# Will this change to a Trainium2 kernel pass its check?

The kernel runs 4 model parts in a row (deberta, fastc, griffin, zamba) on the 8 cores of one Trainium2 chip. It is written with Tile and Bass and kept as a source tree under src/, which a build step joins into one file. The check builds it, runs it in the instruction-level simulator with the race detector on, and compares the outputs with a reference. The source before the change passes.

## The change

~~~diff
--- a/src/common/heads.py
+++ b/src/common/heads.py
@@ -13,7 +13,7 @@
         m, at = h // 2, E * (h % 2)
         for half in range(2):
             r = slice(4 * half, 4 * half + 4)
-            mm = nc.tensor.matmul(psum(h)[:, r, :], lhsT=qT[at : at + E, m, :], rhs=keys[at : at + E, m, r, :], start=True, stop=True)
+            mm = nc.tensor.matmul(psum(h)[:, r, :], lhsT=qT[at : at + E, m, :], rhs=keys[at : at + E, r, m, :], start=True, stop=True)
         mm.then_inc(k.scored, 1)
     def maximum(h):
         top = st[0:T, h : h + 1]
--- a/src/deberta/plan.py
+++ b/src/deberta/plan.py
@@ -1,7 +1,7 @@
 from src.common.arena import BF, F32, GA, GB, LAST, WORK
 from src.deberta.config import C, D, FF, OWN, T
 def place(k):
-    k.place_all(GA, [("keys", (128, C, 8, OWN), BF), ("values", (128, C, D), BF)])
+    k.place_all(GA, [("keys", (128, 8, C, OWN), BF), ("values", (128, C, D), BF)])
     k.place_all(GB, [(f"pos{j}", (128, 3, D), BF) for j in range(4)] + [(n, (1, D), BF) for n in ("row_bo", "row_bdown", "row_gm", "row_bm")])
     k.place_all(LAST, [("stat", (128, 64), F32), ("y0", (128, D), BF), ("vrows", (128, 128), BF), ("vrows1", (128, 128), BF), ("vrows2", (128, 128), BF)])
     end = k.place_all(WORK, OWN_TENSORS)
--- a/src/fastc/plan.py
+++ b/src/fastc/plan.py
@@ -3,7 +3,7 @@
 def place(k):
     k.place_all(LAST + 2560, [("rope", (128, 4, T), F32), ("rot", (128, 128), BF), ("fropein", (128, 2, 32), BF), ("frope4", (128, 2, 4, 32), BF)])
     k.place("f_rows", (128, 2, D), BF, LAST + 5248)
-    k.place_all(GB, [("f_keys", (128, C, 8, OWN), BF), ("f_values", (128, BLOCKS, D), BF), ("f_diag", (128, TAPS * C, 128), BF)])
+    k.place_all(GB, [("f_keys", (128, 8, C, OWN), BF), ("f_values", (128, BLOCKS, D), BF), ("f_diag", (128, TAPS * C, 128), BF)])
     k.place("y1", (128, D), BF, LAST + 256)
     end = k.place_all(WORK, OWN_TENSORS)
     assert end <= LAST, end - WORK
--- a/src/griffin/inproj.py
+++ b/src/griffin/inproj.py
@@ -3,6 +3,7 @@
 from src.griffin.load import column, in_views
 ALU = mybir.AluOpType
 ACT = mybir.ActivationFunctionType
+PIECES = (((0, 2, 0, PART), (2, 1, 0, 64)), ((2, 1, 64, PART), (3, 2, 0, PART), (5, 1, 0, 32)))
 BANKS = ((0, 1, 4, 5, 2), (3, 6, 7, 4, 5))
 def begin(k, n):
     p, a, v, g = n
@@ -11,10 +12,14 @@
     k.nc.tensor.wait_ge(k.pool, g + 2)
     return p, a, v, g + 2
 def project(k, w, bank, count, t):
-    ps = k.bank(bank)[0:count, 0:M]
-    for c in range(4):
-        h = k["g_h"][:, c, :, :].rearrange("p r t -> p (r t)")[:, t * M : t * M + M]
-        mm = k.nc.tensor.matmul(ps, lhsT=w[:, c, :], rhs=h, start=c == 0, stop=c == 3)
+    ps, at = k.bank(bank)[0:count, 0:M], 0
+    for core, some, lo, hi in PIECES[t]:
+        h = k["g_h"][:, core : core + some, :, lo:hi]
+        width = some * (hi - lo)
+        for c in range(4):
+            out = ps[:, at : at + width].rearrange("p (r t) -> p r t", r=some)
+            mm = k.nc.tensor.matmul(out, lhsT=w[:, c, :], rhs=h[:, :, c, :], start=c == 0, stop=c == 3)
+        at += width
     mm.then_inc(k.pe, 1)
     return ps
 def branches(k, n, t, ws, done):
--- a/src/griffin/plan.py
+++ b/src/griffin/plan.py
@@ -2,7 +2,7 @@
 from src.griffin.config import A, B, CH, FF, FIRST, GU, KC, M, N, PART, TAPS, UD
 def place(k):
     branches = lambda kind, t: [(f"g_{kind}a{t}", (128, 8, M), BF), (f"g_{kind}b{t}", (128, 2, M), BF)]
-    k.place_all(GA, [("g_h", (128, 4, 8, PART), BF), *branches("s", 0), *branches("s", 1), ("g_x1", (128, 8, PART), BF)])
+    k.place_all(GA, [("g_h", (128, 8, 4, PART), BF), *branches("s", 0), *branches("s", 1), ("g_x1", (128, 8, PART), BF)])
     k.place_all(GB, [*branches("u", 0), *branches("u", 1)])
     k.place_all(GB, [t for i in range(2) for t in ((f"g_x2{i}", (128, 8, M), BF), (f"g_ss8{i}", (8, M), F32))])
     k.place_all(GB + 10240, [(f"g_hid0{m}", (128, 8, M), BF) for m in range(3)])
--- a/src/schedule.py
+++ b/src/schedule.py
@@ -65,7 +65,7 @@
         n = d_qkv.values(k, n, ws, done)
         f_load.load_small(k, done)
         close(k, done, n, "ident twice rev ones ones32 half cols0 stat x16 xT qT vrows vrows2 w0 w1 w2 banks0 banks1 banks2 banks3")
-    gather(k, k["keys"][:], k["keys_own"][:], "R p m t -> S p m R t")
+    gather(k, k["keys"][:], k["keys_own"][:], "R p m t -> S p R m t")
     gather(k, k["values"][:], k["values_own"][0:96, :], "R (c i) f -> S (R i) c f", c=6)
     with section(k, "d_main") as done:
         nc.sync.wait_ge(k.scored, 1)
@@ -100,7 +100,7 @@
         names = " cols2 g_c g_diaga g_diagb z_heads z_headf z_eps z_skip z_tri z_diag ident twice ones half stat w0 w1 w2 w3 w4 w5"
         close(k, done, n, f_plan.FIRST_PART + names + " banks0 banks1 banks2 banks3")
     hold(k, past_deberta)
-    keys = send(k, k["f_keys"][:], k["f_keys_own"][:], "R p m t -> S p m R t")
+    keys = send(k, k["f_keys"][:], k["f_keys_own"][:], "R p m t -> S p R m t")
     values = send(k, k["f_values"][:], k["f_values_own"][0:96, :], "R (c i) f -> S (R i) c f", c=6)
     receive(k, keys)
     receive(k, values, hold=True)
@@ -131,7 +131,7 @@
         n = g_handover.prepare(k, n, done)
         names = " cols2 ident twice ones half stat w0 w2 w3 w7 w8 w9 w10 w11 banks0 banks1 banks2 banks3"
         close(k, done, n, f_plan.REST + names)
-    gather(k, k["g_h"][:], k["g_hs"][:], "R p c t -> S p c R t")
+    gather(k, k["g_h"][:], k["g_hs"][:], "R p c t -> S p R c t")
     scatter(k, k["g_x1"][:], k["g_xs"][:], "R p S t -> S p R t")
 def griffin(k, ws):
     nc, halves, start = k.nc, range(2), (0, 0, 0, 0)
@@ -141,6 +141,10 @@
         n = g_inproj.begin(k, n)
         for t in halves:
             n = g_inproj.branches(k, n, t, ws, done)
+        nc.sync.wait_ge(k.pe, 1)
+        z_loads = z_plan.loads(k)
+        for i in range(3, 5):
+            ws.load(28 + i, z_loads[i], done)
         close(k, done, n, "g_h g_upa g_upb g_diaga g_diagb g_sidea g_sideb w0 w5 w6 banks0 banks1 banks2 banks3")
         n = z_fold.fold_in(k, n, ws, (*z_fold.PG, *z_fold.DT))
         close(k, done, n, "cols2 w4 z_wdt")
@@ -151,10 +155,6 @@
         for t in halves:
             n = g_gates.gates(k, n if t else start, t, ws)
             n = g_gates.recur(k, n, t, done)
-        nc.sync.wait_ge(k.pe, 4)
-        z_loads = z_plan.loads(k)
-        for i in range(3, 5):
-            ws.load(28 + i, z_loads[i], done)
         names = " ".join(f"g_{x}{tile}{t}" for x in ("u", "uc") for tile in "ab" for t in halves)
         close(k, done, n, f"{names} {tiles('keep')} {tiles('ti')} {tiles('root')} {tiles('trail')} {tiles('side')} w1 g_c banks0 banks1 banks2")
     for t in halves:
@@ -174,24 +174,27 @@
             n = g_mlp.row_scales(k, n if t else start, t)
             for m in range(3):
                 n = g_mlp.hidden(k, n, t, m, ws, done)
-        nc.sync.wait_ge(k.pe, 8)
+        close(k, done, n, "g_x20 g_x21 g_ss80 g_ss81 g_rs0 g_rs1 g_gate g_gel g_c ones32 w2 w3 banks0 banks1 banks2 banks3")
+    hid = lambda t: [send(k, k[f"g_hid{t}{m}"][:], k[f"g_hid{t}{m}own"][:], "R p t -> S p R t") for m in range(3)]
+    for ticket in hid(0):
+        receive(k, ticket)
+    with section(k, "g_down0") as done:
+        n = g_mlp.down(k, start, 0, ws, done)
+        nc.scalar.preload_act_table_set("natural_log_exp_and_others")
+        close(k, done, n, "g_hid00 g_hid01 g_hid02 g_x2T0 ident w3 banks2 banks3")
+    receive(k, send(k, k["z_x"][:], k["y2T0"][:], "R p t -> S p R t"), hold=True)
+    for ticket in hid(1):
+        receive(k, ticket)
+    rows = lambda t: send(k, k["y2all"][256 * t : 256 * t + 256, :], k[f"y2rows{t}"][:], "R p j f -> S (j p) (R f)")
+    receive(k, rows(0))
+    gather(k, k["y1all"][:, :], k["y1"][4:100, :], "R p f -> S (R p) f")
+    return rows
+def zamba(k, ws, rows):
+    nc, z_loads = k.nc, z_plan.loads(k)
+    with section(k, "z_mix") as done:
+        nc.sync.wait_ge(k.pe, 1)
         for i in range(5, 7):
             ws.load(28 + i, z_loads[i], done)
-        close(k, done, n, "g_x20 g_x21 g_ss80 g_ss81 g_rs0 g_rs1 g_gate g_gel g_c ones32 w2 w3 banks0 banks1 banks2 banks3")
-    for t in halves:
-        for m in range(3):
-            gather(k, k[f"g_hid{t}{m}"][:], k[f"g_hid{t}{m}own"][:], "R p t -> S p R t")
-    with section(k, "g_down") as done:
-        for t in halves:
-            n = g_mlp.down(k, n if t else start, t, ws, done)
-        nc.scalar.preload_act_table_set("natural_log_exp_and_others")
-        names = " ".join(f"g_hid{t}{m}" for t in halves for m in range(3))
-        close(k, done, n, names + " g_x2T0 g_x2T1 ident w3 banks2 banks3")
-    receive(k, send(k, k["z_x"][:], k["y2T0"][:], "R p t -> S p R t"), hold=True)
-    return [send(k, k["y1all"][:, :], k["y1"][4:100, :], "R p f -> S (R p) f")] + [send(k, k["y2all"][256 * t : 256 * t + 256, :], k[f"y2rows{t}"][:], "R p j f -> S (j p) (R f)") for t in halves]
-def zamba(k, ws, rows):
-    with section(k, "z_mix") as done:
-        k.nc.sync.wait_ge(k.pe, 4)
         n = z_inproj.project(k, (0, 0, 0, 0), ws)
         n = z_ssd.mix(k, n, done)
         names = "z_x z_sq z_rs z_gate z_tmp z_up z_val z_put z_get z_link z_fade z_m z_ssown z_s z_diag z_tri z_skip z_headf z_eps z_wdt ones"
@@ -199,12 +202,16 @@
     for i in range(2):
         gather(k, k[f"z_v{i}"][:], k[f"z_own{i}"][:], "R p h t -> S p R h t")
     gather(k, k["z_ss"][:], k["z_ssown"][:], "R p i -> S p R i")
-    for ticket in rows:
-        receive(k, ticket)
     mine = k["y2all"][0:256, bass.ds((k.pid_sp % 4) * 256, 256)].rearrange("(j p) n -> p j n", p=128)
-    k.nc.sync.dma_start(out=k["z_res"][:], in_=mine)
-    for i in range(3):
-        store(k, i)
+    nc.sync.dma_start(out=k["z_res"][:], in_=mine)
+    for i in range(2):
+        store(k, i, slice(0, 768))
+    store(k, 2, slice(0, 256))
+    with section(k, "g_down1") as done:
+        n = g_mlp.down(k, (0, 0, 0, 0), 1, ws, done)
+        close(k, done, n, "g_hid10 g_hid11 g_hid12 g_x2T1 ident w3 banks2 banks3")
+    receive(k, rows(1))
+    store(k, 2, slice(256, 512))
     with section(k, "z_out") as done:
         n = z_fold.fold_out(k, (0, 0, 0, 0), ws)
         n = z_outproj.project(k, n, ws, done)
@@ -212,9 +219,9 @@
     for j in range(2):
         gather(k, k[f"y3all{j}"][:], k[f"y3{j}"][:], "R p n -> S p R n")
         out = k.outs[3][128 * j : 128 * j + 128, :].rearrange("p (r n) -> p r n", n=256)
-        (k.nc.sync, k.nc.scalar)[j].dma_start(out=out, in_=k[f"y3all{j}"][:])
-def store(k, i):
+        (nc.sync, nc.scalar)[j].dma_start(out=out, in_=k[f"y3all{j}"][:])
+def store(k, i, rows):
     half = k.outs[i].shape[1] // 2
     for f in (slice(0, half), slice(half, 2 * half)):
-        k.nc.sync.dma_start(out=k.outs[i][:, f], in_=k[f"y{i}all"][:, f])
+        k.nc.sync.dma_start(out=k.outs[i][rows, f], in_=k[f"y{i}all"][rows, f])
 
~~~

## Review

The diff moves z_loads, splits the g_down section into g_down0 and g_down1, and moves sends and receives in src/schedule.py, some later and some earlier. In the griffin and zamba part of src/schedule.py before the change, which sections, sends, receives and waits stand in what order around those hunks?

~~~text
$ cat -n src/schedule.py | sed -n '134,213p'
134	    gather(k, k["g_h"][:], k["g_hs"][:], "R p c t -> S p c R t")
135	    scatter(k, k["g_x1"][:], k["g_xs"][:], "R p S t -> S p R t")
136	def griffin(k, ws):
137	    nc, halves, start = k.nc, range(2), (0, 0, 0, 0)
138	    tiles = lambda x: " ".join(f"g_{x}{t}" for t in "ab")
139	    with section(k, "g_in") as done:
140	        n = z_fold.fold_in(k, start, ws, z_fold.U)
141	        n = g_inproj.begin(k, n)
142	        for t in halves:
143	            n = g_inproj.branches(k, n, t, ws, done)
144	        close(k, done, n, "g_h g_upa g_upb g_diaga g_diagb g_sidea g_sideb w0 w5 w6 banks0 banks1 banks2 banks3")
145	        n = z_fold.fold_in(k, n, ws, (*z_fold.PG, *z_fold.DT))
146	        close(k, done, n, "cols2 w4 z_wdt")
147	    for t in halves:
148	        gather(k, k[f"g_ub{t}"][:], k[f"g_ucb{t}"][0:32, :], "R (b i) t -> S (R i) b t", b=2)
149	        gather(k, k[f"g_ua{t}"][:], k[f"g_uca{t}"][:], "R p t -> S p R t")
150	    with section(k, "g_recur") as done:
151	        for t in halves:
152	            n = g_gates.gates(k, n if t else start, t, ws)
153	            n = g_gates.recur(k, n, t, done)
154	        nc.sync.wait_ge(k.pe, 4)
155	        z_loads = z_plan.loads(k)
156	        for i in range(3, 5):
157	            ws.load(28 + i, z_loads[i], done)
158	        names = " ".join(f"g_{x}{tile}{t}" for x in ("u", "uc") for tile in "ab" for t in halves)
159	        close(k, done, n, f"{names} {tiles('keep')} {tiles('ti')} {tiles('root')} {tiles('trail')} {tiles('side')} w1 g_c banks0 banks1 banks2")
160	    for t in halves:
161	        gather(k, k[f"g_sb{t}"][:], k[f"g_gsb{t}"][0:32, :], "R (b i) t -> S (R i) b t", b=2)
162	        gather(k, k[f"g_sa{t}"][:], k[f"g_gsa{t}"][:], "R p t -> S p R t")
163	    with section(k, "g_out") as done:
164	        for t in halves:
165	            n = g_outproj.project(k, n if t else start, t, ws, done)
166	        close(k, done, n, "g_sa0 g_sb0 g_sa1 g_sb1 g_x1 g_x2T0 g_x2T1 g_sq ones w0 banks0 banks3")
167	        n = z_fold.fold_in(k, n, ws, z_fold.Z)
168	        close(k, done, n, "cols2 w7 w8")
169	    for t in halves:
170	        gather(k, k[f"g_x2{t}"][:], k[f"g_x2b{t}"][:], "R p t -> S p R t")
171	        gather(k, k[f"g_ss8{t}"][:], k[f"g_ssrow{t}"][:], "R p t -> S (R p) t")
172	    with section(k, "g_mlp") as done:
173	        for t in halves:
174	            n = g_mlp.row_scales(k, n if t else start, t)
175	            for m in range(3):
176	                n = g_mlp.hidden(k, n, t, m, ws, done)
177	        nc.sync.wait_ge(k.pe, 8)
178	        for i in range(5, 7):
179	            ws.load(28 + i, z_loads[i], done)
180	        close(k, done, n, "g_x20 g_x21 g_ss80 g_ss81 g_rs0 g_rs1 g_gate g_gel g_c ones32 w2 w3 banks0 banks1 banks2 banks3")
181	    for t in halves:
182	        for m in range(3):
183	            gather(k, k[f"g_hid{t}{m}"][:], k[f"g_hid{t}{m}own"][:], "R p t -> S p R t")
184	    with section(k, "g_down") as done:
185	        for t in halves:
186	            n = g_mlp.down(k, n if t else start, t, ws, done)
187	        nc.scalar.preload_act_table_set("natural_log_exp_and_others")
188	        names = " ".join(f"g_hid{t}{m}" for t in halves for m in range(3))
189	        close(k, done, n, names + " g_x2T0 g_x2T1 ident w3 banks2 banks3")
190	    receive(k, send(k, k["z_x"][:], k["y2T0"][:], "R p t -> S p R t"), hold=True)
191	    return [send(k, k["y1all"][:, :], k["y1"][4:100, :], "R p f -> S (R p) f")] + [send(k, k["y2all"][256 * t : 256 * t + 256, :], k[f"y2rows{t}"][:], "R p j f -> S (j p) (R f)") for t in halves]
192	def zamba(k, ws, rows):
193	    with section(k, "z_mix") as done:
194	        k.nc.sync.wait_ge(k.pe, 4)
195	        n = z_inproj.project(k, (0, 0, 0, 0), ws)
196	        n = z_ssd.mix(k, n, done)
197	        names = "z_x z_sq z_rs z_gate z_tmp z_up z_val z_put z_get z_link z_fade z_m z_ssown z_s z_diag z_tri z_skip z_headf z_eps z_wdt ones"
198	        close(k, done, n, names + " w4 w5 w7 banks0 banks1 banks2 banks3")
199	    for i in range(2):
200	        gather(k, k[f"z_v{i}"][:], k[f"z_own{i}"][:], "R p h t -> S p R h t")
201	    gather(k, k["z_ss"][:], k["z_ssown"][:], "R p i -> S p R i")
202	    for ticket in rows:
203	        receive(k, ticket)
204	    mine = k["y2all"][0:256, bass.ds((k.pid_sp % 4) * 256, 256)].rearrange("(j p) n -> p j n", p=128)
205	    k.nc.sync.dma_start(out=k["z_res"][:], in_=mine)
206	    for i in range(3):
207	        store(k, i)
208	    with section(k, "z_out") as done:
209	        n = z_fold.fold_out(k, (0, 0, 0, 0), ws)
210	        n = z_outproj.project(k, n, ws, done)
211	        close(k, done, n, "z_v0 z_v1 z_ss z_s z_res half cols2 w9 w10 banks0 banks1")
212	    for j in range(2):
213	        gather(k, k[f"y3all{j}"][:], k[f"y3{j}"][:], "R p n -> S p R n")
~~~

The lines show g_down closing g_hid, g_x2T, ident, w3 and banks2/3 before z_mix; the change runs half 1 after z_mix, so g_hid1*, g_x2T1, w3 and ident must outlive z_mix. The diff edits src/griffin/plan.py: at which offsets does it place g_h, g_hid, g_x2T and y2rows, and what does it place on the same bytes?

~~~text
$ cat -n src/griffin/plan.py | sed -n '1,60p'
1	from src.common.arena import BF, F32, GA, GB, LAST, WORK
2	from src.griffin.config import A, B, CH, FF, FIRST, GU, KC, M, N, PART, TAPS, UD
3	def place(k):
4	    branches = lambda kind, t: [(f"g_{kind}a{t}", (128, 8, M), BF), (f"g_{kind}b{t}", (128, 2, M), BF)]
5	    k.place_all(GA, [("g_h", (128, 4, 8, PART), BF), *branches("s", 0), *branches("s", 1), ("g_x1", (128, 8, PART), BF)])
6	    k.place_all(GB, [*branches("u", 0), *branches("u", 1)])
7	    k.place_all(GB, [t for i in range(2) for t in ((f"g_x2{i}", (128, 8, M), BF), (f"g_ss8{i}", (8, M), F32))])
8	    k.place_all(GB + 10240, [(f"g_hid0{m}", (128, 8, M), BF) for m in range(3)])
9	    k.place_all(GA, [(f"g_hid1{m}", (128, 8, M), BF) for m in range(3)])
10	    top = k.place_all(WORK + 34304, [("g_diaga", (128, TAPS, A), BF), ("g_diagb", (128, TAPS, B), BF), ("g_hs", (128, 4, PART), BF), ("g_xs", (128, 8, PART), BF), ("g_c", (128, 16), F32)])
11	    assert top <= LAST, top - WORK
12	    end = k.place_all(WORK, OWN_TENSORS)
13	    assert end <= WORK + 31744, end - WORK
14	    k.place_all(LAST - 2048, [t for i in range(2) for t in ((f"y2T{i}", (128, M), BF), (f"y2rows{i}", (128, 2, 128), BF))])
15	HALVES = [t for i in range(2) for t in ((f"g_uca{i}", (128, M), BF), (f"g_ucb{i}", (128, M), BF), (f"g_gsa{i}", (128, M), BF), (f"g_gsb{i}", (128, M), BF))]
16	HALVES += [t for i in range(2) for t in ((f"g_x2T{i}", (128, M), F32), (f"g_x2b{i}", (128, M), BF), (f"g_ssrow{i}", (1, M), F32), (f"g_rs{i}", (128, M), F32))]
17	HALVES += [(f"g_hid{i}{m}own", (128, M), BF) for i in range(2) for m in range(3)]
18	OWN_TENSORS = [
19	    ("g_upa", (128, N + 4), BF),
20	    ("g_upb", (128, N + 4), BF),
21	    ("g_sidea", (128, N), BF),
22	    ("g_sideb", (128, N), BF),
23	    *[(f"g_{x}{t}", (128, M), F32) for x in ("keep", "ti", "root") for t in "ab"],
24	    ("g_traila", (128, N), F32),
25	    ("g_trailb", (128, N), F32),
26	    ("g_sq", (128, M), BF),
27	    ("g_gate", (128, M), F32),
28	    ("g_gel", (128, M), F32),
29	    *HALVES,
30	]
31	def channel_rows(at, w, pitch):
32	    by_core = w.rearrange("(r a) n -> r a n", a=CH)
33	    out = [("a", at, pitch, by_core[:, 0:A, :])]
34	    return out + [("b", at + (8 + i) * pitch, pitch, by_core[:, A + 16 * i : A + 16 * i + 16, :]) for i in range(2)]
35	def loads(ins):
36	    w = lambda n: ins["griffin_w_" + n][:, :]
37	    out = [[("", 0, A, w("u")[:, 0:A]), ("", 8 * A, A, w("y")[:, 0:A]), ("", 16 * A, 2 * B, w("u")[:, A:CH]), ("", 16 * A + B, 2 * B, w("y")[:, A:CH])]]
38	    r, i = w("r"), w("i")
39	    at = 2 * KC * A
40	    out += [channel_rows(0, r[:, 0:A], A) + channel_rows(KC * A, i[:, 0:A], A) + channel_rows(at, r[:, A:CH], 2 * B) + channel_rows(at + B, i[:, A:CH], 2 * B)]
41	    out[0] += channel_rows(AT_O, w("o"), 128)
42	    out += [[("", 0, FF, w("mgate")), ("", 8 * FF, FF, w("mup")[0:512, :])], [("", 0, FF, w("mup")[512:1024, :]), ("", 4 * FF, 128, w("mdown"))]]
43	    return out
44	AT_O = 16 * A + 16 * B
45	def part(ws, load, at, blocks, width):
46	    return ws.slots[(FIRST + load) % len(ws.slots)][:, at : at + blocks * width].rearrange("p (c n) -> p c n", n=width)
47	def gate(ws, c):
48	    return part(ws, GU, 0, 8, FF)[:, c, :]
49	def up(ws, c):
50	    return part(ws, GU, 8 * FF, 4, FF)[:, c, :] if c < 4 else part(ws, UD, 0, 4, FF)[:, c - 4, :]
~~~

Placement is shown: g_hid1* begins at GA, on the bytes of g_h, and y2T and y2rows lie from LAST-2048. g_hid1* must survive until g_down1, which writes y2T1 and y2rows1, so where do the place calls in src/ put the later tensors, in particular any that begins at GA, WORK or LAST?

~~~text
$ grep -rnE 'place\(|place_all\(|^(GA|GB|LAST|WORK|M|N|PART|FIRST|KC|A|B|CH|FF)\b|^[A-Z, ]+ = .*' src
src/main.py:3:CORES = ("core_a", "core_b", "hbm")
src/main.py:6:VECTORS = ("griffin_b_y", "griffin_b_u", "griffin_rate", "griffin_b_r", "griffin_b_i", "griffin_b_o", "zamba_dt_bias", "zamba_a_log", "zamba_skip")
src/griffin/gates.py:5:ALU = mybir.AluOpType
src/griffin/gates.py:6:ACT = mybir.ActivationFunctionType
src/griffin/gates.py:7:SIZES = (A, B)
src/griffin/handover.py:3:ALU = mybir.AluOpType
src/griffin/handover.py:4:ACT = mybir.ActivationFunctionType
src/griffin/handover.py:5:EDGE, T = 4, 104
src/griffin/config.py:1:N = 512
src/griffin/config.py:2:M = N // 2
src/griffin/config.py:3:D = 1024
src/griffin/config.py:4:A = 128
src/griffin/config.py:5:B = 32
src/griffin/config.py:6:CH = A + B
src/griffin/config.py:7:KC = 10
src/griffin/config.py:8:TAPS = 4
src/griffin/config.py:9:FF = 384
src/griffin/config.py:10:EPS = 1e-6
src/griffin/config.py:11:FIRST = 24
src/griffin/config.py:12:WUY, WRI, GU, UD = 0, 1, 2, 3
src/griffin/config.py:13:PART = 96
src/griffin/config.py:14:COLS = dict(g_a=0, g_m=8, b_y=16, b_u=17, rate=18, b_r=19, b_i=20, b_o=21, b_yb=22, b_ub=23, rateb=24, b_rb=25, b_ib=26, taps=27, tapsb=31)
src/griffin/inproj.py:4:ALU = mybir.AluOpType
src/griffin/inproj.py:5:ACT = mybir.ActivationFunctionType
src/griffin/inproj.py:6:BANKS = ((0, 1, 4, 5, 2), (3, 6, 7, 4, 5))
src/griffin/mlp.py:4:ALU = mybir.AluOpType
src/griffin/mlp.py:5:ACT = mybir.ActivationFunctionType
src/griffin/plan.py:3:def place(k):
src/griffin/plan.py:5:    k.place_all(GA, [("g_h", (128, 4, 8, PART), BF), *branches("s", 0), *branches("s", 1), ("g_x1", (128, 8, PART), BF)])
src/griffin/plan.py:6:    k.place_all(GB, [*branches("u", 0), *branches("u", 1)])
src/griffin/plan.py:7:    k.place_all(GB, [t for i in range(2) for t in ((f"g_x2{i}", (128, 8, M), BF), (f"g_ss8{i}", (8, M), F32))])
src/griffin/plan.py:8:    k.place_all(GB + 10240, [(f"g_hid0{m}", (128, 8, M), BF) for m in range(3)])
src/griffin/plan.py:9:    k.place_all(GA, [(f"g_hid1{m}", (128, 8, M), BF) for m in range(3)])
src/griffin/plan.py:10:    top = k.place_all(WORK + 34304, [("g_diaga", (128, TAPS, A), BF), ("g_diagb", (128, TAPS, B), BF), ("g_hs", (128, 4, PART), BF), ("g_xs", (128, 8, PART), BF), ("g_c", (128, 16), F32)])
src/griffin/plan.py:12:    end = k.place_all(WORK, OWN_TENSORS)
src/griffin/plan.py:14:    k.place_all(LAST - 2048, [t for i in range(2) for t in ((f"y2T{i}", (128, M), BF), (f"y2rows{i}", (128, 2, 128), BF))])
src/griffin/plan.py:15:HALVES = [t for i in range(2) for t in ((f"g_uca{i}", (128, M), BF), (f"g_ucb{i}", (128, M), BF), (f"g_gsa{i}", (128, M), BF), (f"g_gsb{i}", (128, M), BF))]
src/griffin/outproj.py:5:ALU = mybir.AluOpType
src/griffin/outproj.py:6:ACT = mybir.ActivationFunctionType
src/griffin/outproj.py:7:BANKS = ((6, 7), (0, 1))
(176 lines in all)
~~~

That pattern was too broad to reach the other place calls, though it gave M = 256, PART = 96 and the Griffin placement. The diff names z_plan in src/schedule.py: at which offsets does src/zamba/plan.py place tensors over Griffin's?

~~~text
$ grep -rnE '.*' src/zamba/plan.py
1:from concourse import bass
2:from src.common.arena import BF, F32, GA, GB, LAST, WORK
3:from src.zamba.config import CH, E, H, N, OWN, TAPS, TILES
4:def place(k):
5:    k.place_all(LAST + 5248 + 2048, [("z_wdt", (128, 16, H), BF), ("z_heads", (128, 3, H), BF)])
6:    k.place_all(GA + 12288, [("z_x", (128, 8, N), BF)])
7:    k.place_all(GB, [("z_v0", (128, 8, 2, N), BF), ("z_v1", (128, 8, 2, N), BF), ("z_ss", (128, 8, 2), F32)])
8:    k.place("y3all0", (128, 8, OWN), BF, GA + 12288)
9:    k.place("y3all1", (128, 8, OWN), BF, GB + 18432)
10:    k.place("z_diag", (128, TAPS * TILES, 128), BF, GA + 18432)
11:    k.place("z_tri", (128, 2, N), F32, WORK + 31744)
12:    k.place_all(WORK + 37952, [("z_skip", (128, H, E), BF), ("z_headf", (128, 3, H), F32), ("z_eps", (128, 2), F32)])
13:    end = k.place_all(WORK, OWN_TENSORS)
14:    assert end <= WORK + 28736, end - WORK
15:    k.place("z_m", (128, H, 384), BF, WORK)
16:OWN_TENSORS = [
17:    ("z_sq", (128, 8, N), BF),
18:    ("z_rs", (128, N), F32),
19:    ("z_gate", (128, H, N), BF),
20:    ("z_tmp", (128, H, N), F32),
21:    ("z_up", (128, TILES, N + 4), BF),
22:    ("z_val", (128, 2, CH), BF),
23:    ("z_put", (128, N), BF),
24:    ("z_get", (128, N), BF),
25:    ("z_link", (128, 384), F32),
26:    ("z_fade", (128, 2, 384), F32),
27:    ("z_own0", (128, 2, N), BF),
28:    ("z_own1", (128, 2, N), BF),
29:    ("z_ssown", (128, 2), F32),
30:    ("z_s", (128, 96), F32),
31:    ("y30", (128, OWN), BF),
32:    ("y31", (128, OWN), BF),
33:    ("z_res", (128, 2, OWN), BF),
34:]
35:def group_columns(pid):
36:    return 4096 + (pid // 4) * 128, 4352 + (pid // 4) * 128
37:def loads(k):
38:    w = lambda n: k.ins["zamba_w_" + n]
39:    pid = k.pid_sp
40:    out = [[("", i * 16 * 128, 128, w("u")[:, bass.ds(at, 128)]) for i, at in enumerate(group_columns(pid))]]
(43 lines in all)
~~~

Zamba places its own tensors from WORK, below the bound WORK + 28736, while g_x2T1 and g_hid1*own sit in Griffin's list from WORK too. Hazards to settle: whether g_x2T1 shares WORK bytes with Zamba's tiles, w3 slot reuse, pe counts, bank order, y2rows. What do Zamba's N, H, TILES, CH and OWN come to?

~~~text
$ grep -rnE '.*' src/zamba/config.py
1:N = 256
2:D = 2048
3:F = 1024
4:H = 4
5:E = 128
6:CH = H * E
7:TAPS = 4
8:OWN = 256
9:EPS = 1e-5
10:FIRST = 28
11:WPG, WU, WZ, WO = 0, 1, 3, 5
12:TILES = 6
13:COLS = dict(g_a=35, g_o=51, taps=83, put=99, get=103)
~~~

The WORK overlap depends on how the placer lays tensors out and what a shared byte makes it do; src/griffin/plan.py and src/zamba/plan.py import from src.common.arena. What do the lines of src/common/arena.py give for the base offsets, the alignment and the handling of overlapping tensors?

~~~text
$ grep -rnE '.*' src/common/arena.py
1:from concourse import mybir
2:BF = mybir.dt.bfloat16
3:F32 = mybir.dt.float32
4:U8 = mybir.dt.uint8
5:SLOT = 9216
6:SLOTS = 12
7:RING = 0
8:CONST = RING + SLOT * SLOTS
9:GA = CONST + 4096
10:GB = GA + 24576
11:WORK = GB + 24576
12:LAST = WORK + 41312
13:END = WORK + 48896
14:class Kit:
15:    def __init__(self, tc, ins, outs, stack):
16:        self.tc, self.nc, self.ins, self.outs = tc, tc.nc, ins, outs
17:        self.base = -(-self.nc.sbuf_base // 32) * 32
18:        stack.enter_context(self.nc.sbuf_tensor("arena", [128, END], U8))
19:        self.ps = [self.nc.alloc_psum_tensor(f"banks{i}", [128, 1024], F32) for i in range(4)]
20:        self.t = {f"banks{i}": ps for i, ps in enumerate(self.ps)}
21:        self.pe, self.act, self.dve, self.pool = (tc.alloc_semaphore("count_" + n) for n in ("pe", "act", "dve", "pool"))
22:        for name in ("scored", "topped", "exped", "turned", "copied0", "copied1", "mixed", "upped", "acted"):
23:            setattr(self, name, tc.alloc_semaphore(name))
24:        self.got = [tc.alloc_semaphore(f"got{i}") for i in range(8)]
25:    def place(self, name, shape, dtype, offset):
26:        size = 4 if dtype == F32 else 2
27:        width = size
28:        for n in shape[1:]:
29:            width *= n
30:        assert offset % 32 == 0 and offset + width <= END, (name, offset, width)
31:        self.t[name] = self.nc.alloc_sbuf_tensor_at(name, list(shape), dtype, offset=self.base + offset)
32:        return self.t[name]
33:    def place_all(self, start, table):
34:        for name, shape, dtype in table:
35:            self.place(name, shape, dtype, start)
36:            width = 4 if dtype == F32 else 2
37:            for n in shape[1:]:
38:                width *= n
39:            start += -(-width // 32) * 32
40:        return start
(46 lines in all)
~~~

The arena rounds each width up to 32. With M=256, N=512: g_x2T1 starts 24640 past WORK (4160+6144+4096+512+2048+4096+3584), ends 25664. Zamba puts z_res at 25568 (24544+512+512), so 96 bytes overlap, and y31 too. The diff calls g_mlp.down in g_down1 after the z_res load: does src/griffin/mlp.py read g_x2T1 there?

~~~text
$ cat -n src/griffin/mlp.py | sed -n '1,60p'
1	from concourse import mybir
2	from src.griffin.config import D, FF, M, UD
3	from src.griffin.plan import gate, part, up
4	ALU = mybir.AluOpType
5	ACT = mybir.ActivationFunctionType
6	def row_scales(k, n, t):
7	    p, a, v, g = n
8	    nc, rs, ps = k.nc, k[f"g_rs{t}"][:], k.bank(6 + t)[:, 0:M]
9	    nc.scalar.preload_act_table_set("natural_log_exp_and_others")
10	    nc.tensor.matmul(ps, lhsT=k["ones32"][0:8, :], rhs=k[f"g_ss8{t}"][:], start=True, stop=True).then_inc(k.pe, 1)
11	    nc.scalar.wait_ge(k.pe, p + 1)
12	    nc.scalar.activation(out=rs, in_=ps, func=ACT.Ln, scale=1.0 / D, bias=k["g_c"][:, 8:9]).then_inc(k.act, 1)
13	    nc.scalar.wait_ge(k.act, a + 1)
14	    nc.scalar.activation(out=rs, in_=rs, func=ACT.Exp, scale=-0.5).then_inc(k.act, 1)
15	    nc.scalar.preload_act_table(ACT.Gelu_apprx_tanh)
16	    nc.vector.wait_ge(k.act, a + 2)
17	    return p + 1, a + 2, v, g
18	def hidden(k, n, t, m, ws, done):
19	    p, a, v, g = n
20	    nc, at, rs = k.nc, 2 * m, k[f"g_rs{t}"][:]
21	    ps = [k.bank(at + j)[:, 0:M] for j in range(2)]
22	    if t:
23	        nc.tensor.wait_ge(k.dve, v - 6)
24	    for j, w in enumerate((gate, up)):
25	        for c in range(8):
26	            mm = nc.tensor.matmul(ps[j], lhsT=w(ws, c)[:, m * 128 : m * 128 + 128], rhs=k[f"g_x2{t}"][:, c, :], start=c == 0, stop=c == 7)
27	        mm.then_inc(k.pe, 1)
28	    nc.vector.wait_ge(k.pe, p + 1)
29	    nc.vector.wait_ge(k.dve, v)
30	    nc.vector.tensor_tensor(out=k["g_gate"][:], in0=ps[0], in1=rs, op=ALU.mult).then_inc(k.dve, 1)
31	    nc.scalar.wait_ge(k.dve, v + 1)
32	    nc.scalar.activation(out=k["g_gel"][:], in_=k["g_gate"][:], func=ACT.Gelu_apprx_tanh).then_inc(k.act, 1)
33	    nc.vector.wait_ge(k.act, a + 1)
34	    nc.vector.tensor_tensor(out=k["g_gate"][:], in0=k["g_gel"][:], in1=rs, op=ALU.mult).then_inc(k.dve, 1)
35	    nc.vector.wait_ge(k.dve, v + 2)
36	    nc.vector.wait_ge(k.pe, p + 2)
37	    own = k[f"g_hid{t}{m}own"][:]
38	    nc.vector.tensor_tensor(out=own, in0=k["g_gate"][:], in1=ps[1], op=ALU.mult).then_inc(k.dve, 1)
39	    done[(k.dve, v + 3)] = [own]
40	    return p + 2, a + 1, v + 3, g
41	def down(k, n, t, ws, done):
42	    p, a, v, g = n
43	    nc, w, ps = k.nc, part(ws, UD, 4 * FF, 24, 128), k.bank(6 + t)[:, 0:M]
44	    for m in range(3):
45	        for r in range(8):
46	            mm = nc.tensor.matmul(ps, lhsT=w[:, 3 * r + m, :], rhs=k[f"g_hid{t}{m}"][:, r, :], start=m == r == 0, stop=m == 2 and r == 7)
47	    mm.then_inc(k.pe, 1)
48	    y2T, rows = k[f"y2T{t}"], k.bank16(4 + t)[:, 0:M]
49	    nc.vector.wait_ge(k.pe, p + 1)
50	    nc.vector.tensor_tensor(out=y2T[:], in0=ps, in1=k[f"g_x2T{t}"][:], op=ALU.add).then_inc(k.dve, 1)
51	    nc.tensor.wait_ge(k.dve, v + 1)
52	    for j in range(2):
53	        mm = nc.tensor.transpose(rows[:, j * 128 : j * 128 + 128], y2T[:, j * 128 : j * 128 + 128], k["ident"][:])
54	    mm.then_inc(k.pe, 1)
55	    nc.scalar.wait_ge(k.pe, p + 2)
56	    nc.scalar.copy(out=k[f"y2rows{t}"][:], in_=rows.rearrange("p (j f) -> p j f", f=128)).then_inc(k.act, 1)
57	    done[(k.act, a + 1)] = [k[f"y2rows{t}"][:]]
58	    done.setdefault((k.dve, v + 1), []).append(y2T[:])
59	    done.setdefault((k.pe, p + 2), []).append(y2T[:])
60	    return p + 2, a + 1, v + 1, g
~~~

Line 50 of src/griffin/mlp.py adds g_x2T1 on nc.vector inside down, whose call for t = 1 now follows the nc.sync load of z_res; the two share WORK+25568 to 25664. Where are section, close, send, receive, gather and hold defined?

~~~text
$ grep -rnE 'def (section|close|send|receive|gather|scatter|hold|prefetch)\b|tile_critical|tile_release|add_dep|release|drain|barrier' src
src/common/section.py:3:def section(k, name):
src/common/section.py:5:    with k.tc.tile_critical(name=name, done=done):
src/common/section.py:7:def close(k, done, n, names):
src/common/exchange.py:12:def send(k, dst, src, pattern, **sizes):
src/common/exchange.py:15:def receive(k, ticket, hold=False):
src/common/exchange.py:18:def signal(k, release):
src/common/exchange.py:20:    return sem, k.cc.remote_sem_update_broadcast(sem, release=[t[:] for t in release]).ins.remote_sem_inc()
src/common/exchange.py:21:def hold(k, ticket):
src/common/exchange.py:23:def gather(k, dst, src, pattern, **sizes):
src/common/exchange.py:25:def scatter(k, dst, src, pattern):
~~~

The result gives section and close in src/common/section.py lines 3 and 7, and send, receive and hold in src/common/exchange.py. To decide whether g_x2T1 and z_res are ordered or merely overwritten: how does section declare the tensors it reads and writes, and what does close do with its names?

~~~text
$ cat -n src/common/section.py | sed -n '1,40p'
1	from contextlib import contextmanager
2	@contextmanager
3	def section(k, name):
4	    done = {}
5	    with k.tc.tile_critical(name=name, done=done):
6	        yield done
7	def close(k, done, n, names):
8	    tensors = [k[name] for name in names.split()]
9	    for sem, count in zip((k.pe, k.act, k.dve, k.pool), n):
10	        if count:
11	            done.setdefault((sem, count), []).extend(t[:] for t in tensors)
~~~

The load of z_res stands between receives and outside any section. What do the lines of src/common/exchange.py emit for send and receive, and what does hold do?

~~~text
$ grep -rnE '.*' src/common/exchange.py
1:from contextlib import contextmanager
2:ALL = [list(range(8))]
3:TRANSFERS = 40
4:@contextmanager
5:def open_exchange(k, landing):
6:    with k.tc.collective(replica_groups=ALL, shared_outs=[t[:] for t in landing], sems=TRANSFERS) as cc:
7:        k.cc, k.sent = cc, 0
8:        yield
9:def next_sem(k):
10:    k.sent += 1
11:    return k.cc.sems[k.sent - 1]
12:def send(k, dst, src, pattern, **sizes):
13:    sem = next_sem(k)
14:    return sem, k.cc.remote_dma_broadcast_einops(dst, src, remote_sem=sem, repeat=pattern, sizes=sizes or None), dst
15:def receive(k, ticket, hold=False):
16:    sem, n, dst = ticket
17:    k.cc.wait_inc(sem, n, acquire=[dst], block_collective=hold)
18:def signal(k, release):
19:    sem = next_sem(k)
20:    return sem, k.cc.remote_sem_update_broadcast(sem, release=[t[:] for t in release]).ins.remote_sem_inc()
21:def hold(k, ticket):
22:    k.cc.wait_inc(*ticket, block_collective=True)
23:def gather(k, dst, src, pattern, **sizes):
24:    receive(k, send(k, dst, src, pattern, **sizes))
25:def scatter(k, dst, src, pattern):
26:    sem = next_sem(k)
27:    n = k.cc.remote_dma_broadcast_einops(dst, src, remote_sem=sem, rearrange=pattern)
28:    k.cc.wait_inc(sem, n, acquire=[dst])
~~~

section passes name and done to tile_critical, and close lists names per engine count; receive gives acquire and block_collective. Whether g_down1 waits for the z_res load by bytes, or the two race, is open. Where do lib/concourse lines define tile_critical and its handling of overlapping accesses?

~~~text
$ grep -rnE 'def tile_critical|class .*Critical|overlap.*(SBUF|sbuf|tensor)|another tensor|stale|uninitiali[sz]ed|unwritten' lib/concourse
(library or docs, not printed)
~~~

The search did not settle the ordering; it pointed to lib/concourse/tile_rust.pyi line 849 for tile_critical and line 1127 for its boundary instructions. Does the description at 849 say how a section is ordered against earlier accesses of the same bytes, such as the z_res load before g_down1, and what the done table means?

~~~text
$ cat -n lib/concourse/tile_rust.pyi | sed -n '845,915p'
(library or docs, not printed)
~~~

The stub at 849 gives the signature, with done as counts mapped to accesses, and does not show the ordering rule, so whether g_down1 waits for the z_res load stays open. The offsets are settled: z_res covers the last 96 bytes of g_x2T1, which down reads on nc.vector. What does the check report for the changed kernel?

## Verdict

1. The change transposes keys, f_keys and g_h, moves zamba loads, and splits g_down: half 1 now runs after z_mix, in g_down1.
2. Memory before: g_down closed g_x2T0 and g_x2T1 before zamba loaded z_res.
3. Memory now: src/schedule.py loads z_res by nc.sync.dma_start before g_down1. src/griffin/mlp.py line 50 then adds g_x2T1 to the bank. src/griffin/plan.py puts g_x2T1 at WORK+24640 to 25664 (4160+6144+4096+512+2048+4096+3584 = 24640). src/zamba/plan.py puts z_s at 24160, y30 at 24544, y31 at 25056 and z_res at 25568. Bytes 25568 to 25664, which are 24 float32 columns, are z_res data when half 1 reads them.
4. This weighs most: y2T1 gets foreign values in columns 232 to 255. Tile likely orders the section after the load by bytes, so the read is ordered but of another tensor's memory; the stub does not show that rule, and a race report stays open.
5. g_hid1* fills GA to GA+12288; z_x, y3all0 and z_diag start at or after GA+12288: closed. y2T and y2rows start at LAST-2048, past z_eps: closed.
6. Ring: load 27 is slot 3; zamba loads 31 to 34 are slots 7 to 10, so w3 is not overwritten by them.
7. Open: the accumulation of several pieces in one bank, the pe waits of 1, and other readers of g_h and keys were not read.

Forecast: bad read.

## The check

~~~text
tile_stack_deberta_fastc_griffin_zamba.py: 40 modules, 1875 lines
E   concourse.bass_interp.WorkerFailure: Worker process crashed during simulation: 4 (exit code 1), 6 (exit code 1), 7 (exit code 1)
E   Worker 4 raised RuntimeError: Attempt to read data for sbuf tensor timed_kernel/g_x2T1_232 (id: 145) accessed memory that's potentially conflicting with
E     - timed_kernel/z_res_275 (debug: Some(OpDebugInfo(OpDebugInfoData { op_name: None, tensorizer_id: None, filename: Some("tile_stack_deberta_fastc_griffin_zamba.py"), lineno: Some(34), bass_funcname: Some("common_arena__Kit.place"), kernel_name: Some("test_tile_stack_deberta_fastc_griffin_zamba:timed_kernel"), 
E    [len(self.mem_ids) = 189]
E   caused by RuntimeError: in instruction I-3414: OpDebugInfo(OpDebugInfoData { op_name: None, tensorizer_id: None, filename: Some("tile_stack_deberta_fastc_griffin_zamba.py"), lineno: Some(1223), bass_funcname: Some("griffin_mlp__down"), kernel_name: Some("test_tile_stack_deberta_fastc_griffin_zamba:timed_kernel"), 
E   (The other workers' errors are in this exception's `raised`, and on stderr.)
1 failed
~~~

## Finding the cause

The check names g_x2T1 read in griffin_mlp__down (instruction I-3414) with bytes last written through z_res. To choose between moving the load and moving the tensor: which lines of src/ write or read z_res, y30, y31 and g_x2T, and which sections list them?

~~~text
$ grep -rnE 'z_res|y3[01{]|g_x2T|g_x2b|g_ssrow' src
src/griffin/mlp.py:50:    nc.vector.tensor_tensor(out=y2T[:], in0=ps, in1=k[f"g_x2T{t}"][:], op=ALU.add).then_inc(k.dve, 1)
src/griffin/plan.py:16:HALVES += [t for i in range(2) for t in ((f"g_x2T{i}", (128, M), F32), (f"g_x2b{i}", (128, M), BF), (f"g_ssrow{i}", (1, M), F32), (f"g_rs{i}", (128, M), F32))]
src/griffin/outproj.py:17:    for name in ("g_x2b", "g_x2T"):
src/griffin/outproj.py:22:    nc.scalar.activation(out=k["g_sq"][:], in_=k[f"g_x2b{t}"][:], func=ACT.Square).then_inc(k.act, 1)
src/griffin/outproj.py:27:    nc.scalar.copy(out=k[f"g_ssrow{t}"][:], in_=row).then_inc(k.act, 1)
src/griffin/outproj.py:28:    done[(k.dve, v + 1)] = [k[f"g_x2b{t}"][:]]
src/griffin/outproj.py:29:    done[(k.act, a + 2)] = [k[f"g_ssrow{t}"][:]]
src/schedule.py:166:        close(k, done, n, "g_sa0 g_sb0 g_sa1 g_sb1 g_x1 g_x2T0 g_x2T1 g_sq ones w0 banks0 banks3")
src/schedule.py:170:        gather(k, k[f"g_x2{t}"][:], k[f"g_x2b{t}"][:], "R p t -> S p R t")
src/schedule.py:171:        gather(k, k[f"g_ss8{t}"][:], k[f"g_ssrow{t}"][:], "R p t -> S (R p) t")
src/schedule.py:184:        close(k, done, n, "g_hid00 g_hid01 g_hid02 g_x2T0 ident w3 banks2 banks3")
src/schedule.py:206:    nc.sync.dma_start(out=k["z_res"][:], in_=mine)
src/schedule.py:212:        close(k, done, n, "g_hid10 g_hid11 g_hid12 g_x2T1 ident w3 banks2 banks3")
src/schedule.py:218:        close(k, done, n, "z_v0 z_v1 z_ss z_s z_res half cols2 w9 w10 banks0 banks1")
src/schedule.py:220:        gather(k, k[f"y3all{j}"][:], k[f"y3{j}"][:], "R p n -> S p R n")
src/zamba/plan.py:31:    ("y30", (128, OWN), BF),
src/zamba/plan.py:32:    ("y31", (128, OWN), BF),
src/zamba/plan.py:33:    ("z_res", (128, 2, OWN), BF),
src/zamba/outproj.py:26:        nc.vector.scalar_tensor_tensor(out=k[f"y3{i}"][:], in0=k.bank(2 * i)[:, 0:OWN], scalar=s[:, 44 + i : 45 + i], in1=k["z_res"][:, i, :], op0=ALU.mult, op1=ALU.add).then_inc(k.dve, 1)
src/zamba/outproj.py:27:        done[(k.dve, v + 3 + i)] = [k[f"y3{i}"][:]]
~~~

The load of z_res stands at src/schedule.py line 206, the close that lists g_x2T1 for g_down1 at 212 and the close that lists z_res at 218; y30 and y31 are written at src/zamba/outproj.py line 26, by the instructions that read z_res. The other workers' errors were cut off in the printed result: does check.log name tensor pairs besides g_x2T1 and z_res?

~~~text
$ grep -rnE 'Attempt to read|^E +- timed_kernel|RaceCondition|SemaphoreRace|uninitialized|deadlock' check.log
33:RuntimeError: Attempt to read data for sbuf tensor timed_kernel/g_x2T1_232 (id: 145) accessed memory that's potentially conflicting with
53:RuntimeError: Attempt to read data for sbuf tensor timed_kernel/g_x2T1_232 (id: 145) accessed memory that's potentially conflicting with
73:RuntimeError: Attempt to read data for sbuf tensor timed_kernel/g_x2T1_232 (id: 145) accessed memory that's potentially conflicting with
90:E   Worker 4 raised RuntimeError: Attempt to read data for sbuf tensor timed_kernel/g_x2T1_232 (id: 145) accessed memory that's potentially conflicting with
91:E     - timed_kernel/z_res_275 (debug: Some(OpDebugInfo(OpDebugInfoData { op_name: None, tensorizer_id: None, filename: Some("tile_stack_deberta_fastc_griffin_zamba.py"), lineno: Some(34), bass_funcname: Some("common_arena__Kit.place"), kernel_name: Some("test_tile_stack_deberta_fa
~~~

Every read failure that check.log names, at lines 33, 53, 73 and 90, is g_x2T1, and the pair printed is with z_res. The load is wanted early, so the tensor moves instead: to WORK+25664, just past g_x2T1, over g_x2b1 and g_ssrow1, which are sent at src/schedule.py lines 170 and 171. Does the kernel then pass?

The check names a read of g_x2T1 in griffin_mlp__down that meets bytes last written through z_res. src/griffin/plan.py puts g_x2T1 at WORK+24640 to 25664. src/zamba/plan.py puts z_res at WORK+25568 to 26592, so they share 96 bytes. The change moved half 1 of g_mlp.down into g_down1, after z_mix, while src/schedule.py line 206 loads z_res ahead of it. The load therefore overwrites 24 float32 columns of g_x2T1 before line 50 of src/griffin/mlp.py adds them. Before the change g_down had read both halves first. y30 and y31 share other bytes of g_x2T1, but line 26 of src/zamba/outproj.py writes them in z_out, after g_down1.

~~~diff
--- a/src/zamba/plan.py
+++ b/src/zamba/plan.py
@@ -13,6 +13,7 @@
     end = k.place_all(WORK, OWN_TENSORS)
     assert end <= WORK + 28736, end - WORK
     k.place("z_m", (128, H, 384), BF, WORK)
+    k.place("z_res", (128, 2, OWN), BF, WORK + 25664)
 OWN_TENSORS = [
     ("z_sq", (128, 8, N), BF),
     ("z_rs", (128, N), F32),
@@ -30,7 +31,6 @@
     ("z_s", (128, 96), F32),
     ("y30", (128, OWN), BF),
     ("y31", (128, OWN), BF),
-    ("z_res", (128, 2, OWN), BF),
 ]
 def group_columns(pid):
     return 4096 + (pid // 4) * 128, 4352 + (pid // 4) * 128
~~~

The kernel likely passes: z_res then fills WORK+25664 to 26688, and g_x2T1 ends at 25664. g_x2b1 and g_ssrow1 under it are sent before g_mlp, so the early load stays and no other read is likely disturbed.

~~~text
tile_stack_deberta_fastc_griffin_zamba.py: 40 modules, 1875 lines
Relative error of output 0 in the simulator: 3.781e-03
Relative error of output 1 in the simulator: 5.708e-03
Relative error of output 2 in the simulator: 8.386e-03
Relative error of output 3 in the simulator: 9.517e-03
1 passed
~~~

The fix was run again with one part left out at a time (lines of the changed kernel):
- src/zamba/plan.py:16: needed; without it: E   KeyError: 'z_res'
- src/zamba/plan.py:33: not needed, the check passes without it.

What is left of the fix, which passes:

~~~diff
--- a/src/zamba/plan.py
+++ b/src/zamba/plan.py
@@ -13,6 +13,7 @@
     end = k.place_all(WORK, OWN_TENSORS)
     assert end <= WORK + 28736, end - WORK
     k.place("z_m", (128, H, 384), BF, WORK)
+    k.place("z_res", (128, 2, OWN), BF, WORK + 25664)
 OWN_TENSORS = [
     ("z_sq", (128, 8, N), BF),
     ("z_rs", (128, N), F32),
~~~

## Why

The change fails because src/schedule.py moves g_mlp.down for half 1 into g_down1, after z_mix, while the nc.sync load of z_res stands ahead of it. src/griffin/plan.py puts g_x2T1 at WORK+24640 to 25664 and src/zamba/plan.py puts z_res from WORK+25568, so the load overwrites 96 bytes per partition that line 50 of src/griffin/mlp.py still has to read. The check named this pair in griffin_mlp__down. With z_res placed at WORK+25664 and the order unchanged the kernel passed, which bears out the overlap.

In these runs the read of g_x2T1 failed where the load of z_res onto shared bytes preceded it, and held where the load came after it, as in the source before the change, or touched none of its bytes, as in the version that passed.

Read before the verdict: src/schedule.py:134-213, src/griffin/plan.py:1-60, src/griffin/mlp.py:1-60, src/common/section.py:1-40, lib/concourse/tile_rust.pyi:845-915.
